# Will this change to a Trainium2 kernel pass its check?

The kernel runs 4 model parts in a row (moonenc, mixerb, ret350, qwenmoe) on the 8 cores of one Trainium2 chip. It is written with Tile and Bass and kept as a source tree under src/, which a build step joins into one file. The check builds it, runs it in the instruction-level simulator with the race detector on, and compares the outputs with a reference. The source before the change passes.

## The change

~~~diff
--- a/src/schedule.py
+++ b/src/schedule.py
@@ -53,7 +53,8 @@
     todo = steps(k, ins, outs)
     for stage in STAGES:
         arena.enter(stage)
-        k.stream.pump(stage)
-        for step in todo.get(stage, ()):
-            step()
+        with tc.nc.named_scope(stage):
+            for step in todo.get(stage, ()):
+                step()
+            k.stream.pump(stage)
 
~~~

## Review

The change moves k.stream.pump(stage) after the steps of each stage and wraps both in a named scope. The first question is what src/schedule.py does around this loop: which stages exist, and what the arena and the stream are.

~~~text
$ cat -n src/schedule.py | sed -n '1,70p'
1	from src.common import consts, rank0
2	from src.common.arena import Arena, Buf
3	from src.common.base import BF16
4	from src.common.kernel import Kernel
5	from src.common.stream import Stream
6	from src.mixerb import channel_mlp, norm, plan as mixer_plan, start as mixer_start, token_mix
7	from src.moonenc import attention, mlp, out_proj, plan as moon_plan, qkv, start as moon_start
8	from src.qwenmoe import attention as qwen_attention, out_proj as qwen_out, plan as qwen_plan, qkv as qwen_qkv, start as qwen_start
9	from src.ret350 import mlp as ret_mlp, out_proj as ret_out, plan as ret_plan, qkvg, retention, start as ret_start
10	STAGES = ["setup", *moon_plan.STAGES, *mixer_plan.STAGES, *ret_plan.STAGES, *qwen_plan.STAGES, "end"]
11	SHARDS = ret_plan.SHARDS | qwen_plan.SHARDS
12	def hand_over_bufs():
13	    return [
14	        Buf("y0", (80, 416), BF16, "mx.norm", "mx.tok"),
15	        Buf("y1", (80, 768), BF16, "mx.chan", "rt.core"),
16	        Buf("y2", (64, 1024), BF16, "rt.mlp", "qw.attn"),
17	        Buf("y0all", (80, 8, 416), BF16, "mx.tok", "mx.chan"),
18	        Buf("y1all", (80, 8, 768), BF16, "rt.core", "rt.out"),
19	        Buf("y2all", (64, 8, 1024), BF16, "qw.attn", "qw.out"),
20	    ]
21	def steps(k, ins, outs):
22	    nc = k.nc
23	    store = lambda i, first, blocks: rank0.store_rows(k, outs[i], k.buf(f"y{i}all")[:], k.buf(f"y{i}")[:], first, blocks)
24	    def setup():
25	        pid = nc.sync.partition_id()
26	        consts.make(k)
27	        moon_start.load_rows(k, pid)
28	        mixer_start.load_rows(k, pid)
29	        moon_start.pads(k)
30	        moon_start.widen(k)
31	    out = {"setup": [setup]}
32	    for i in range(2):
33	        for s, f in (("qkv", qkv.emit), ("attn", attention.emit), ("out", out_proj.emit), ("mlp", mlp.emit)):
34	            out[f"m{i}.{s}"] = [lambda f=f, i=i: f(k, i)]
35	    out["m1.qkv"] += [lambda: ret_start.tables(k), lambda: ret_start.fade(k), lambda: mixer_start.reorder(k)]
36	    out["mx.norm"] = [lambda: nc.scalar.copy(k.buf("y0")[:], k.buf("m.x")[:]), lambda: norm.emit(k)]
37	    out["mx.tok"] = [lambda: token_mix.emit(k), lambda: store(0, 0, 5)]
38	    out["mx.chan"] = [lambda: channel_mlp.emit(k)]
39	    out["rt.qkvg"] = [lambda: qkvg.emit(k)]
40	    out["rt.core"] = [lambda: retention.emit(k), lambda: store(1, 0, 5), lambda: qwen_start.emit(k)]
41	    out["rt.out"] = [lambda: ret_out.emit(k)]
42	    out["rt.mlp"] = [lambda: ret_mlp.emit(k)]
43	    out["qw.qkv"] = [lambda: qwen_qkv.emit(k)]
44	    out["qw.attn"] = [lambda: qwen_attention.emit(k), lambda: store(2, 128, 4)]
45	    out["qw.out"] = [lambda: qwen_out.emit(k)]
46	    return out
47	def run(tc, stack, ins, outs):
48	    bufs = consts.bufs("setup", "end") + hand_over_bufs()
49	    bufs += moon_plan.bufs() + mixer_plan.bufs() + ret_plan.bufs() + qwen_plan.bufs()
50	    loads = moon_plan.loads(ins) + mixer_plan.loads(ins) + ret_plan.loads(ins) + qwen_plan.loads(ins)
51	    arena = Arena(tc, stack, bufs, STAGES)
52	    k = Kernel(tc, ins, outs, arena, Stream(tc.nc, arena, loads))
53	    todo = steps(k, ins, outs)
54	    for stage in STAGES:
55	        arena.enter(stage)
56	        k.stream.pump(stage)
57	        for step in todo.get(stage, ()):
58	            step()
~~~

Lines 54 to 58 of src/schedule.py show the order arena.enter, pump, steps. The Stream class comes from src/common/stream.py. What does pump(stage) issue, and on which queue?

~~~text
$ cat -n src/common/stream.py | sed -n '1,80p'
1	from dataclasses import dataclass
2	@dataclass(frozen=True)
3	class Load:
4	    stage: str
5	    buf: str
6	    index: tuple
7	    src: object
8	class Stream:
9	    def __init__(self, nc, arena, loads):
10	        self.nc, self.arena = nc, arena
11	        self.loads = list(loads)
12	    def pump(self, stage):
13	        for x in self.loads:
14	            if x.stage == stage:
15	                self.nc.sync.dma_start(out=self.arena.get(x.buf)[x.index], in_=x.src)
~~~

The same lines of src/schedule.py show that arena.enter(stage) runs before pump. How does src/common/arena.py place the buffers?

~~~text
$ cat -n src/common/arena.py | sed -n '1,80p'
1	from dataclasses import dataclass
2	from src.common.base import PSUM, nbytes
3	SBUF_BYTES = 205 * 1024
4	BANK_BYTES = 2048
5	BANKS = 8
6	ALIGN = 64
7	@dataclass(frozen=True)
8	class Buf:
9	    name: str
10	    shape: tuple
11	    dtype: object
12	    first: str
13	    last: str
14	    @property
15	    def size(self):
16	        n = nbytes(self.dtype)
17	        for d in self.shape[1:]:
18	            n *= d
19	        return -(-n // ALIGN) * ALIGN
20	def solve(bufs, stages):
21	    at = {s: i for i, s in enumerate(stages)}
22	    placed, offsets = [], {}
23	    for b in sorted(bufs, key=lambda b: (-b.size, at[b.first])):
24	        assert b.name not in offsets and at[b.first] <= at[b.last], b
25	        taken = sorted((o, o + p.size) for o, p in placed if at[p.first] <= at[b.last] and at[b.first] <= at[p.last])
26	        offset = 0
27	        for low, high in taken:
28	            if offset + b.size <= low:
29	                break
30	            offset = max(offset, high)
31	        placed.append((offset, b))
32	        offsets[b.name] = offset
33	    return offsets, max(o + p.size for o, p in placed)
34	class Arena:
35	    def __init__(self, tc, stack, bufs, stages):
36	        self.bufs = {b.name: b for b in bufs}
37	        self.stages = stages
38	        self.offsets, self.used = solve(bufs, stages)
39	        assert self.used <= SBUF_BYTES, f"the plan needs {self.used} of {SBUF_BYTES} bytes"
40	        self.sbuf = stack.enter_context(tc.tile_pool(name="arena", bufs=1))
41	        self.psum = stack.enter_context(tc.tile_pool(name="banks", bufs=1, space=PSUM))
42	        self.stage = stages[0]
43	        self.live, self.count = {}, 0
44	    def enter(self, stage):
45	        self.stage = stage
46	    def get(self, name):
47	        b, at = self.bufs[name], self.stages.index
48	        assert at(b.first) <= at(self.stage) <= at(b.last), f"{name} used in {self.stage}, planned {b.first}..{b.last}"
49	        if name not in self.live:
50	            tag = name.replace(".", "_")
51	            self.live[name] = self.sbuf.tile(list(b.shape), b.dtype, name=tag, tag=tag, offset=self.offsets[name])
52	        return self.live[name]
53	    def bank(self, first, shape, dtype):
54	        self.count += 1
55	        tag = f"bank{first}_{self.count}"
56	        return self.psum.tile(list(shape), dtype, name=tag, tag=tag, offset=first * BANK_BYTES)
~~~

Stream.pump issues nc.sync.dma_start for each load of the stage, and Arena.get allocates a tile lazily at a fixed offset, asserting only first and last stage. Line 35 of src/schedule.py calls ret_start.tables and ret_start.fade in stage m1.qkv. At which stage are the loads in src/ret350/plan.py, and what first and last stage has each ret buffer?

~~~text
$ cat -n src/ret350/plan.py | sed -n '1,80p'
1	from src.common.arena import Buf
2	from src.common.base import BF16, CORES, F32, I32
3	from src.common.norms import SCRATCH
4	from src.common.stream import Load
5	from src.ret350.config import BLOCKS, HALF, HC, HIDDEN, KC, OC, ROWS, TOKENS, WIDTH
6	STAGES = ["rt.qkvg", "rt.core", "rt.out", "rt.mlp"]
7	HEAD_SHARD, HALF_SHARD = ("core_a", "core_b"), ("core_a", "core_b", "hbm")
8	SHARDS = {
9	    "ret350_w_q": (None, HEAD_SHARD),
10	    "ret350_w_k": (None, HEAD_SHARD),
11	    "ret350_w_v": (None, HALF_SHARD),
12	    "ret350_w_g": (None, HALF_SHARD),
13	    "ret350_log_decay": (HEAD_SHARD,),
14	}
15	def bufs():
16	    return [
17	        Buf("rt.x", (ROWS, WIDTH), F32, "rt.qkvg", "rt.mlp"),
18	        Buf("rt.scratch", (ROWS, SCRATCH), F32, "rt.qkvg", "rt.mlp"),
19	        Buf("rt.junk", (ROWS, WIDTH), BF16, "rt.qkvg", "rt.mlp"),
20	        Buf("rt.hn", (ROWS, WIDTH), BF16, "rt.qkvg", "rt.mlp"),
21	        Buf("rt.ga", (128, KC), BF16, "m1.qkv", "rt.qkvg"),
22	        Buf("rt.gm", (128, KC), BF16, "m1.qkv", "rt.mlp"),
23	        Buf("rt.hTm", (128, 2, 16, KC, 2), BF16, "rt.qkvg", "rt.qkvg"),
24	        Buf("rt.hT", (128, 2, CORES, 16 * KC * 2), BF16, "rt.qkvg", "rt.qkvg"),
25	        Buf("rt.wq", (128, KC, 256), BF16, "m1.qkv", "rt.qkvg"),
26	        Buf("rt.wk", (128, KC, 256), BF16, "m1.qkv", "rt.qkvg"),
27	        Buf("rt.wvg", (128, KC, 2 * HALF), BF16, "m1.qkv", "rt.qkvg"),
28	        Buf("rt.tables", (128, 2, 4, 128), BF16, "m1.qkv", "mx.norm"),
29	        Buf("rt.turns", (128, 2, TOKENS), BF16, "m1.qkv", "rt.qkvg"),
30	        Buf("rt.decay16", (128, 1), BF16, "m1.qkv", "mx.norm"),
31	        Buf("rt.decay", (128, 1), F32, "m1.qkv", "mx.norm"),
32	        Buf("rt.gap", (128, TOKENS), I32, "m1.qkv", "mx.norm"),
33	        Buf("rt.fade", (128, 2, TOKENS), F32, "m1.qkv", "rt.core"),
34	        Buf("rt.qT", (128, 2, TOKENS), BF16, "rt.qkvg", "rt.core"),
35	        Buf("rt.kT", (128, 2, TOKENS), BF16, "rt.qkvg", "rt.core"),
36	        Buf("rt.work", (128, 4, TOKENS), F32, "rt.qkvg", "rt.qkvg"),
37	        Buf("rt.v", (128, BLOCKS, HALF), BF16, "rt.qkvg", "rt.core"),
38	        Buf("rt.th", (128, HALF), F32, "rt.qkvg", "rt.qkvg"),
39	        Buf("rt.sg", (128, BLOCKS, HALF), BF16, "rt.qkvg", "rt.core"),
40	        Buf("rt.sgall", (ROWS, CORES, HALF), BF16, "rt.qkvg", "rt.out"),
41	        Buf("rt.pT", (128, BLOCKS, TOKENS), BF16, "rt.core", "rt.core"),
42	        Buf("rt.mix", (128, BLOCKS, HALF), BF16, "rt.core", "rt.core"),
43	        Buf("rt.mixall", (ROWS, CORES, HALF), BF16, "rt.core", "rt.out"),
44	        Buf("rt.y", (ROWS, CORES * HALF), BF16, "rt.out", "rt.out"),
45	        Buf("rt.yT", (128, OC, ROWS), BF16, "rt.out", "rt.out"),
46	        Buf("rt.wo", (128, OC, WIDTH), BF16, "mx.norm", "rt.out"),
47	        Buf("rt.wup", (128, KC, HIDDEN), BF16, "mx.chan", "rt.mlp"),
48	        Buf("rt.hT2", (128, KC, ROWS), BF16, "rt.mlp", "rt.mlp"),
49	        Buf("rt.hidT", (128, HC, ROWS), BF16, "rt.mlp", "rt.mlp"),
50	        Buf("rt.wdown", (128, HC, WIDTH), BF16, "rt.qkvg", "rt.mlp"),
51	    ]
52	def loads(ins):
53	    g = lambda name: ins["ret350_" + name]
54	    whole = (slice(None),)
55	    rows, gain = (lambda w, c: w.rearrange("(p c) n -> p c n", c=c)), (lambda v: v.rearrange("(p c) -> p c", c=KC))
56	    part = lambda a, b: (slice(None), slice(None), slice(a, b))
57	    s = "m1.qkv"
58	    return [
59	        Load(s, "rt.decay16", whole, g("log_decay").partition_broadcast(128)),
60	        Load(s, "rt.tables", (slice(None), 0), g("cos").rearrange("(c p) n -> p c n", p=128)),
61	        Load(s, "rt.tables", (slice(None), 1), g("sin").rearrange("(c p) n -> p c n", p=128)),
62	        Load(s, "rt.ga", whole, gain(g("g_a"))),
63	        Load(s, "rt.gm", whole, gain(g("g_m"))),
64	        Load(s, "rt.wq", whole, rows(g("w_q"), KC)),
65	        Load(s, "rt.wk", whole, rows(g("w_k"), KC)),
66	        Load(s, "rt.wvg", part(0, HALF), rows(g("w_v"), KC)),
67	        Load(s, "rt.wvg", part(HALF, 2 * HALF), rows(g("w_g"), KC)),
68	        Load("mx.norm", "rt.wo", whole, rows(g("w_o"), OC)),
69	        Load("mx.chan", "rt.wup", whole, rows(g("w_up"), KC)),
70	        Load("rt.qkvg", "rt.wdown", whole, g("w_down").rearrange("(c p) n -> p c n", p=128)),
71	    ]
~~~

Lines 57 to 61 of src/ret350/plan.py put rt.decay16 and rt.tables at stage m1.qkv, the stage whose steps on line 35 of src/schedule.py call ret_start.tables and ret_start.fade. Which buffers do the lines of the ret350 start file read and write?

~~~text
$ grep -rnE . src/ret350/start.py
1:from src.common.base import ACT, ALU, BF16
2:from src.ret350.config import TOKENS
3:def tables(k):
4:    nc = k.nc
5:    for i in range(2):
6:        ps = k.bank(7 - i, (128, 4, 128), BF16)
7:        for c in range(4):
8:            nc.tensor.transpose(ps[:, c, :], k.buf("rt.tables")[:, i, c, :], k.buf("ident")[:])
9:        nc.vector.tensor_copy(k.buf("rt.turns")[:, i, :], ps[:].rearrange("p c t -> p (c t)"))
10:def fade(k):
11:    nc = k.nc
12:    nc.vector.tensor_copy(k.buf("rt.decay")[:], k.buf("rt.decay16")[:])
13:    for h in range(2):
14:        gap, out = k.buf("rt.gap"), k.buf("rt.fade")[:, h, :]
15:        place = dict(pattern=[[1, TOKENS]], base=-h, channel_multiplier=-2)
16:        nc.gpsimd.iota(gap[:], **place)
17:        nc.vector.tensor_scalar(out, gap[:], 0.0, None, op0=ALU.max)
18:        nc.scalar.activation(out, out, ACT.Exp, scale=k.buf("rt.decay")[:])
19:        nc.gpsimd.affine_select(out=out, in_=out, compare_op=ALU.is_ge, fill=0.0, **place)
~~~

In stage m1.qkv the transpose on line 8 of src/ret350/start.py and the copy on line 12 now precede the loads of rt.tables and rt.decay16. What do the libraries say about reading a tile before any write?

~~~text
$ grep -rnE '[Uu]ninit|unwritten|never written|not written|before (it|being|any) w|read before|no writer|without.*writ' lib/concourse
(library or docs, not printed)
~~~

The scan for words on unwritten reads covered lib/concourse with many unrelated lines. Which lines of the docs name reading a tile without data, a tile that has no writes, or a missing producer?

~~~text
$ grep -rnE '(no|any|without a|first|missing) (prior |earlier |previous )?(write|writer|producer)\b' docs
(library or docs, not printed)
~~~

The grep over lib/concourse pointed to check_uninitialized_reads at lib/concourse/bass_interp_rust.pyi line 453, on by default and raising. What exactly does it raise on, and does it cover bytes left by another tensor?

~~~text
$ cat -n lib/concourse/bass_interp_rust.pyi | sed -n '440,490p'
(library or docs, not printed)
~~~

The docs grep pointed to docs/trainium-docs/programming-models/02-tile.md line 48 on offsets. What waits does Tile add for overlapping tiles and for a tile that is read before it is written?

~~~text
$ cat -n docs/trainium-docs/programming-models/02-tile.md | sed -n '20,80p'
(library or docs, not printed)
~~~

Line 48 of 02-tile.md ties the wait to a tile's first write; that line does not treat a read before the first write. The interpreter stub names the uninitialised-read check, on by default. Does src/ itself switch this check off, fence the order of the queue by hand, or use manual scheduling that could refuse the new order?

~~~text
$ grep -rnE 'check_uninit|manual_schedule|TileContext|add_dep|semaphore|named_scope|uninit|auto_bufs|rt\.(tables|decay16|decay|turns)' src
src/schedule.py:35:    out["m1.qkv"] += [lambda: ret_start.tables(k), lambda: ret_start.fade(k), lambda: mixer_start.reorder(k)]
src/ret350/start.py:8:            nc.tensor.transpose(ps[:, c, :], k.buf("rt.tables")[:, i, c, :], k.buf("ident")[:])
src/ret350/start.py:9:        nc.vector.tensor_copy(k.buf("rt.turns")[:, i, :], ps[:].rearrange("p c t -> p (c t)"))
src/ret350/start.py:12:    nc.vector.tensor_copy(k.buf("rt.decay")[:], k.buf("rt.decay16")[:])
src/ret350/start.py:18:        nc.scalar.activation(out, out, ACT.Exp, scale=k.buf("rt.decay")[:])
src/ret350/plan.py:28:        Buf("rt.tables", (128, 2, 4, 128), BF16, "m1.qkv", "mx.norm"),
src/ret350/plan.py:29:        Buf("rt.turns", (128, 2, TOKENS), BF16, "m1.qkv", "rt.qkvg"),
src/ret350/plan.py:30:        Buf("rt.decay16", (128, 1), BF16, "m1.qkv", "mx.norm"),
src/ret350/plan.py:31:        Buf("rt.decay", (128, 1), F32, "m1.qkv", "mx.norm"),
src/ret350/plan.py:59:        Load(s, "rt.decay16", whole, g("log_decay").partition_broadcast(128)),
src/ret350/plan.py:60:        Load(s, "rt.tables", (slice(None), 0), g("cos").rearrange("(c p) n -> p c n", p=128)),
src/ret350/plan.py:61:        Load(s, "rt.tables", (slice(None), 1), g("sin").rearrange("(c p) n -> p c n", p=128)),
src/ret350/qkvg.py:27:    cos, sin = k.buf("rt.turns")[:, 0, :], k.buf("rt.turns")[:, 1, :]
~~~

The last grep showed no setting in src/ that switches the uninitialised-read check off, and no writer of rt.tables and rt.decay16 beyond the loads on lines 59 to 61 of src/ret350/plan.py. The remaining doubt is whether a read without writer stops the build. Does a later section of 02-tile.md treat a read placed ahead of its write as unrunnable?

~~~text
$ cat -n docs/trainium-docs/programming-models/02-tile.md | sed -n '180,259p'
(library or docs, not printed)
~~~

That section shows dependencies tracked from the history of tile accesses and slots assigned in the scheduler's stage; it does not say that an early read is refused. The open question is whether the build accepts the reads of rt.tables and rt.decay16 ahead of their loads. What does the check report for them?

## Verdict

1. The change issues Stream.pump(stage) after the steps of a stage. The loads of a stage now follow the steps of that stage in program order.
2. The stage concerned is m1.qkv. Lines 59 to 61 of src/ret350/plan.py load rt.decay16 and rt.tables in m1.qkv. Line 35 of src/schedule.py runs ret_start.tables and ret_start.fade in that stage; lines 8 and 12 of src/ret350/start.py read these tiles. Before, these loads preceded their readers in program order. Now no write of either tile precedes its read.
3. Arena placement: the lifetimes stay the same, and line 48 of 02-tile.md says, of tiles placed by offset, that a first write waits for the last use of each tile that was written there before it. That line names no such wait for a read. The offset of rt.tables was not worked out, so whether its bytes are unwritten or another tensor's stayed open.
4. By the stub of ShadowMemory (lib/concourse/bass_interp_rust.pyi lines 461 to 465), check_uninitialized_reads at its default makes a read of either kind of bytes raise; the switch is off for runs that do not test data values. The grep found no line in src/ that switches it off.
5. Open: the build might stop on a read before the first write, as a deadlock or a refusal. No line read states such a rule, so a bad read is likely.

Forecast: bad read.

## The check

~~~text
tile_stack_moonenc_mixerb_ret350_qwenmoe.py: 40 modules, 1042 lines
E   concourse.bass_interp.WorkerFailure: Worker process crashed during simulation: 1 (exit code 1), 2 (exit code 1), 3 (exit code 1), 4 (exit code 1), 5 (exit code 1), 6 (exit code 1), 7 (exit code 1), 8 (exit code 1)
E   Worker 1 raised RuntimeError: Attempt to read data for sbuf tensor rt_decay16_634 (id: 67) accessed memory that's potentially conflicting with
E     - m0_pT_289 (debug: Some(OpDebugInfo(OpDebugInfoData { op_name: None, tensorizer_id: None, filename: Some("tile_stack_moonenc_mixerb_ret350_qwenmoe.py"), lineno: Some(65), bass_funcname: Some("common_arena__Arena.get"), kernel_name: Some("test_tile_stack_moonenc_mixerb_ret350_qwenmoe:timed_kernel/m0.attn"), 
E    [len(self.mem_ids) = 157]
E   caused by RuntimeError: in instruction I-635: OpDebugInfo(OpDebugInfoData { op_name: None, tensorizer_id: None, filename: Some("tile_stack_moonenc_mixerb_ret350_qwenmoe.py"), lineno: Some(966), bass_funcname: Some("ret350_start__fade"), kernel_name: Some("test_tile_stack_moonenc_mixerb_ret350_qwenmoe:timed_kernel/m1.qkv"), 
E   (The other workers' errors are in this exception's `raised`, and on stderr.)
1 failed
~~~

## Finding the cause

The run named rt_decay16_634 read in fade at m1.qkv on bytes written through m0_pT_289, which fits the late load. Where does src/ read or write the wup, wo, wdown and qw load buffers?

~~~text
$ grep -rnE 'buf\(.*(rt\.w|qw\.|rt\.g|w(up|down|qkv|o)\b|bdown|\.ga|\.gm)' src
src/qwenmoe/start.py:4:    nc, raw, gain, w, work = k.nc, k.buf(f"qw.w{n}raw"), k.buf("qw.ga"), k.buf(f"qw.w{n}"), k.buf("qw.fold")
src/qwenmoe/start.py:21:                nc.tensor.transpose(ps[rows, c, :], k.buf("qw.tables")[:, i, c, :], k.buf("ident")[:])
src/qwenmoe/start.py:22:        nc.vector.tensor_copy(k.buf("qw.turns")[:, i, :], ps[:].rearrange("p c t -> p (c t)"))
src/qwenmoe/start.py:25:    nc.vector.tensor_copy(k.buf("qw.ga")[:], k.buf("qw.ga16")[:])
src/qwenmoe/start.py:29:    mask = k.buf("qw.mask")
src/qwenmoe/attention.py:6:    nc, qT, kT, p = k.nc, k.buf("qw.qT"), k.buf("qw.kT"), k.buf("qw.p")
src/qwenmoe/attention.py:13:        nc.tensor.matmul(ps[:, j, own], lhsT=k.buf("ident")[:], rhs=k.buf("qw.mask")[:], start=False, stop=True, skip_group_check=True)
src/qwenmoe/attention.py:15:        top, total = k.buf("qw.max")[:, i : i + 1], k.buf("qw.sum")[:, i : i + 1]
src/qwenmoe/attention.py:22:    nc, p, pT, v = k.nc, k.buf("qw.p"), k.buf("qw.pT"), k.buf("qw.v")
src/qwenmoe/attention.py:31:    nc.scalar.copy(k.buf("qw.mixT")[:, h], out[:])
src/qwenmoe/attention.py:38:    exchange.gather(k.tc, k.buf("qw.mixall")[:].rearrange("p r h t -> p r (h t)"), flat("qw.mixT"), "R p f -> S p R f")
src/qwenmoe/out_proj.py:7:    nc, mix, y, every = k.nc, k.buf("qw.mixall"), k.buf("qw.y"), k.buf("qw.yall")
src/qwenmoe/out_proj.py:10:        pairs = [(mix[:, c // 2, c % 2, u::BLOCKS], k.buf("qw.wo")[:, c, :]) for c in range(OC)]
src/qwenmoe/out_proj.py:12:        nc.vector.tensor_tensor(y[:, u], k.buf("qw.xcols")[:, u], ps[:], op=ALU.add)
src/qwenmoe/qkv.py:10:    nc, x2 = k.nc, k.buf("qw.x2")
src/qwenmoe/qkv.py:13:    exchange.scatter(k.tc, k.buf("qw.xcols")[:], x2[:], "R (u a) (S c) -> S (R a) u c", a=BLOCK)
src/qwenmoe/qkv.py:15:    nc, hn = k.nc, k.buf("qw.hn")
src/qwenmoe/qkv.py:16:    rms_norm(nc, hn[:], k.buf("y2")[0:ROWS], k.buf("qw.scratch"), k.buf("qw.junk")[:], Y, EPS)
src/qwenmoe/qkv.py:19:    mine = k.buf("qw.hTm")
src/qwenmoe/qkv.py:21:    exchange.gather(k.tc, k.buf("qw.hT")[:].rearrange("p (r a) k -> p r (a k)", r=CORES), mine[:].rearrange("p a k -> p (a k)"), "R p f -> S p R f")
src/qwenmoe/qkv.py:25:    hT = k.buf("qw.hT")
src/qwenmoe/qkv.py:26:    cos, sin = k.buf("qw.turns")[:, 0, :], k.buf("qw.turns")[:, 1, :]
src/qwenmoe/qkv.py:28:        w, b, ps = k.buf(f"qw.w{n}"), k.buf(f"qw.b{n}"), k.bank(j, (128, 2, TOKENS), F32)
src/qwenmoe/qkv.py:32:        out, work = k.buf(f"qw.{n}T"), k.buf("qw.work")
src/qwenmoe/qkv.py:36:        pairs = [(hT[:, 128 * i : 128 * (i + 1), c], k.buf("qw.wv")[:, c, :]) for c in range(KC)]
src/qwenmoe/qkv.py:37:        accumulate(nc, ps[:, i, :], [(ones[0:1, 0:128], k.buf("qw.bv")[:])] + pairs)
src/qwenmoe/qkv.py:38:    nc.scalar.copy(k.buf("qw.v")[:], ps[:])
src/mixerb/channel_mlp.py:16:    up, bup, hidT = k.buf("mx.wup"), k.buf("mx.bup"), k.buf("mx.hidT")
src/mixerb/channel_mlp.py:26:        pairs = [(hidT[:, m, :], k.buf("mx.wdown")[:, m, cols]) for m in range(HC)]
src/mixerb/channel_mlp.py:27:        accumulate(nc, ps[:], [(ones[0:1, 0:ROWS], k.buf("mx.bdown")[:, cols])] + pairs)
src/ret350/start.py:14:        gap, out = k.buf("rt.gap"), k.buf("rt.fade")[:, h, :]
src/ret350/mlp.py:13:    gained(nc, hT[:], ps[:], k.buf("rt.gm")[:])
src/ret350/mlp.py:14:    up = k.buf("rt.wup")
src/ret350/mlp.py:24:        accumulate(nc, ps[:], [(hidT[:, m, :], k.buf("rt.wdown")[:, m, cols]) for m in range(HC)])
src/ret350/out_proj.py:33:        accumulate(nc, ps[:], [(yT[:, c, :], k.buf("rt.wo")[:, c, cols]) for c in range(OC)])
src/ret350/qkvg.py:17:    mine, gain = k.buf("rt.hTm"), k.buf("rt.ga")[:].unsqueeze(2).unsqueeze(3).to_broadcast([128, KC, 2, 16])
src/ret350/qkvg.py:29:        w, banks = k.buf(f"rt.w{name}"), [k.bank(2 * j + s, (128, TOKENS), F32) for s in range(2)]
src/ret350/qkvg.py:32:        out, work = k.buf(f"rt.{name}T"), k.buf("rt.work")
src/ret350/qkvg.py:38:        accumulate(nc, ps[:], [(tokens[:, 128 * b : 128 * (b + 1), c, h], k.buf("rt.wvg")[:, c, :]) for c in range(KC)])
src/moonenc/mlp.py:10:    hT, wup, hidT = k.buf(p + "hT"), k.buf(p + "wup"), k.buf(p + "hidT")
(44 lines in all)
~~~

The setup step also calls consts.make. Which buffers does it read or write?

~~~text
$ grep -rnE . src/common/consts.py
1:from src.common.base import ALU, BF16, F32
2:from src.common.arena import Buf
3:def bufs(first, last):
4:    return [
5:        Buf("ident", (128, 128), BF16, first, last),
6:        Buf("ones", (128, 256), BF16, first, last),
7:    ]
8:def identity(nc, out):
9:    nc.gpsimd.memset(out, 0.0)
10:    nc.gpsimd.affine_select(out=out, in_=out, compare_op=ALU.not_equal, fill=1.0, base=0, pattern=[[-1, out.shape[1]]], channel_multiplier=1)
11:def make(k):
12:    identity(k.nc, k.buf("ident")[:])
13:    k.nc.gpsimd.memset(k.buf("ones")[:], 1.0)
~~~

The steps tables and fade could move one stage later, to m1.attn, where their loads would stand ahead. Who calls k.bank in src/, so that banks 6 and 7 of ret_start.tables can be compared with those of attention and out_proj?

~~~text
$ grep -rnE 'bank\(' src
src/qwenmoe/start.py:17:        ps = k.bank(7, (128, 2, 128), BF16)
src/qwenmoe/attention.py:8:    ps = k.bank(3 + h, (128, 2, TOKENS), F32)
src/qwenmoe/attention.py:23:    ps = k.bank(5 + h, (128, 3, 128), BF16)
src/qwenmoe/attention.py:27:    out = k.bank(h, (128, TOKENS), F32)
src/qwenmoe/out_proj.py:9:        ps = k.bank(2 + u, (128, COLS), F32)
src/qwenmoe/qkv.py:17:    ps = k.bank(7, (128, KC, ROWS), BF16)
src/qwenmoe/qkv.py:28:        w, b, ps = k.buf(f"qw.w{n}"), k.buf(f"qw.b{n}"), k.bank(j, (128, 2, TOKENS), F32)
src/qwenmoe/qkv.py:34:    ps = k.bank(2, (128, 2, COLS), F32)
src/mixerb/channel_mlp.py:13:    ps = k.bank(7, (128, KC, ROWS), BF16)
src/mixerb/channel_mlp.py:18:        ps = k.bank(g % 4, (128, GROUP, ROWS), F32)
src/mixerb/channel_mlp.py:25:        ps = k.bank(4 + j, (ROWS, WIDTH // 2), F32)
src/mixerb/token_mix.py:10:    ps = k.bank(0, (128, TC, PER_CORE), F32)
src/mixerb/token_mix.py:18:        ps = k.bank(1 + g, (ROWS, 4, PER_CORE), F32)
src/ret350/start.py:6:        ps = k.bank(7 - i, (128, 4, 128), BF16)
src/ret350/mlp.py:11:    ps = k.bank(7, (128, KC, ROWS), BF16)
src/ret350/mlp.py:16:        ps = k.bank(2 + g, (128, GROUP, ROWS), F32)
src/ret350/mlp.py:23:        ps = k.bank(4 + j, (ROWS, WIDTH // 2), F32)
src/ret350/out_proj.py:26:        ps = k.bank(6 + j, (128, OC // 2, ROWS), BF16)
src/ret350/out_proj.py:32:        ps = k.bank(j, (ROWS, WIDTH // 2), F32)
src/ret350/retention.py:11:        ps = k.bank(u, (128, TOKENS), F32)
src/ret350/retention.py:16:        ps = k.bank(4 + b, (128, 2, HALF), F32)
src/ret350/qkvg.py:15:    ps = k.bank(7, (128, KC, ROWS), BF16)
src/ret350/qkvg.py:29:        w, banks = k.buf(f"rt.w{name}"), [k.bank(2 * j + s, (128, TOKENS), F32) for s in range(2)]
src/ret350/qkvg.py:37:        ps = k.bank(4 + u, (128, 2 * HALF), F32)
src/common/arena.py:53:    def bank(self, first, shape, dtype):
src/common/kernel.py:8:    def bank(self, first, shape, dtype):
src/common/kernel.py:9:        return self.arena.bank(first, shape, dtype)
src/moonenc/mlp.py:12:        ps = k.bank(1 + g, (128, b - a, ROWS), F32)
src/moonenc/mlp.py:17:    y = k.bank(0, (ROWS, WIDTH), F32)
src/moonenc/attention.py:8:    mix = k.bank(6, (ROWS, HEADS, VPAD), F32)
src/moonenc/attention.py:12:            s = k.bank(2 * half, (ROWS, 2, 512), F32)
src/moonenc/attention.py:16:        ps = k.bank(7, (128, ROWS), BF16)
src/moonenc/attention.py:21:            sT = k.bank(4 + half, (128, BLOCKS, ROWS), F32)
src/moonenc/out_proj.py:8:    ps = k.bank(7, (KP, KC, ROWS), BF16)
src/moonenc/out_proj.py:12:    y = k.bank(0, (ROWS, WIDTH), F32)
src/moonenc/qkv.py:12:    ps = k.bank(7, (KP, KC, ROWS), BF16)
src/moonenc/qkv.py:20:    psv = k.bank(2, (ROWS, WIDTH), F32)
src/moonenc/qkv.py:21:    psqk = [k.bank(j, (ROWS, WIDTH), F32) for j in range(2)]
src/moonenc/qkv.py:31:        ps = k.bank(7, (128, PAIRS, ROWS), BF16)
~~~

The move would also leave rt.fade and rt.turns to be written in m1.attn. Which lines of src/ name rt.fade, rt.turns, rt.gap or rt.decay, and is any of them read before m1.attn ends?

~~~text
$ grep -rnE 'rt\.(fade|turns|gap|decay|tables)' src
src/schedule.py:35:    out["m1.qkv"] += [lambda: ret_start.tables(k), lambda: ret_start.fade(k), lambda: mixer_start.reorder(k)]
src/ret350/start.py:8:            nc.tensor.transpose(ps[:, c, :], k.buf("rt.tables")[:, i, c, :], k.buf("ident")[:])
src/ret350/start.py:9:        nc.vector.tensor_copy(k.buf("rt.turns")[:, i, :], ps[:].rearrange("p c t -> p (c t)"))
src/ret350/start.py:12:    nc.vector.tensor_copy(k.buf("rt.decay")[:], k.buf("rt.decay16")[:])
src/ret350/start.py:14:        gap, out = k.buf("rt.gap"), k.buf("rt.fade")[:, h, :]
src/ret350/start.py:18:        nc.scalar.activation(out, out, ACT.Exp, scale=k.buf("rt.decay")[:])
src/ret350/plan.py:28:        Buf("rt.tables", (128, 2, 4, 128), BF16, "m1.qkv", "mx.norm"),
src/ret350/plan.py:29:        Buf("rt.turns", (128, 2, TOKENS), BF16, "m1.qkv", "rt.qkvg"),
src/ret350/plan.py:30:        Buf("rt.decay16", (128, 1), BF16, "m1.qkv", "mx.norm"),
src/ret350/plan.py:31:        Buf("rt.decay", (128, 1), F32, "m1.qkv", "mx.norm"),
src/ret350/plan.py:32:        Buf("rt.gap", (128, TOKENS), I32, "m1.qkv", "mx.norm"),
src/ret350/plan.py:33:        Buf("rt.fade", (128, 2, TOKENS), F32, "m1.qkv", "rt.core"),
src/ret350/plan.py:59:        Load(s, "rt.decay16", whole, g("log_decay").partition_broadcast(128)),
src/ret350/plan.py:60:        Load(s, "rt.tables", (slice(None), 0), g("cos").rearrange("(c p) n -> p c n", p=128)),
src/ret350/plan.py:61:        Load(s, "rt.tables", (slice(None), 1), g("sin").rearrange("(c p) n -> p c n", p=128)),
src/ret350/retention.py:13:        fade = k.buf("rt.fade")[:, u % 2, 0 : TOKENS - first]
src/ret350/qkvg.py:27:    cos, sin = k.buf("rt.turns")[:, 0, :], k.buf("rt.turns")[:, 1, :]
~~~

The lines of src/ret350/start.py, qkvg.py and retention.py show rt.turns read in qkvg.py and rt.fade in retention.py, which are emitted in rt.qkvg and rt.core; src/moonenc/attention.py takes banks 6 and 7 as ret_start.tables does, and src/moonenc/out_proj.py shares bank 7 with it. Does moving tables and fade to m1.attn, behind the loads of m1.qkv, cure the bad read?

The message names rt_decay16_634, read in ret350_start fade at m1.qkv, where the bytes were last written through m0_pT_289, an m0.attn tile. Line 12 of src/ret350/start.py reads rt.decay16, and line 8 reads rt.tables. Lines 59 to 61 of src/ret350/plan.py load both in m1.qkv, and line 35 of src/schedule.py ran fade and tables in that same stage. The change put k.stream.pump(stage) behind the loop over the steps, so these reads come before the loads in program order. No earlier write of rt.decay16 or rt.tables then stands before these reads, and the read of rt.decay16 finds bytes last written through m0_pT_289.

~~~diff
--- a/src/schedule.py
+++ b/src/schedule.py
@@ -32,7 +32,8 @@
     for i in range(2):
         for s, f in (("qkv", qkv.emit), ("attn", attention.emit), ("out", out_proj.emit), ("mlp", mlp.emit)):
             out[f"m{i}.{s}"] = [lambda f=f, i=i: f(k, i)]
-    out["m1.qkv"] += [lambda: ret_start.tables(k), lambda: ret_start.fade(k), lambda: mixer_start.reorder(k)]
+    out["m1.qkv"] += [lambda: mixer_start.reorder(k)]
+    out["m1.attn"] += [lambda: ret_start.tables(k), lambda: ret_start.fade(k)]
     out["mx.norm"] = [lambda: nc.scalar.copy(k.buf("y0")[:], k.buf("m.x")[:]), lambda: norm.emit(k)]
     out["mx.tok"] = [lambda: token_mix.emit(k), lambda: store(0, 0, 5)]
     out["mx.chan"] = [lambda: channel_mlp.emit(k)]
~~~

The check likely passes. The loads of rt.tables and rt.decay16 at the end of m1.qkv precede their readers in m1.attn, the buffer lifetimes stay as planned, and the readers of rt.turns and rt.fade come in later stages. The bank waits in m1.attn are the residual risk.

~~~text
tile_stack_moonenc_mixerb_ret350_qwenmoe.py: 40 modules, 1043 lines
Relative error of output 0 in the simulator: 4.070e-03
Relative error of output 1 in the simulator: 4.966e-03
Relative error of output 2 in the simulator: 7.353e-03
Relative error of output 3 in the simulator: 8.129e-03
1 passed
~~~

## Why

The change put k.stream.pump(stage) behind the steps in src/schedule.py. In m1.qkv, fade in src/ret350/start.py copies rt.decay16 and tables transposes rt.tables, while src/ret350/plan.py loads both in that same stage, so the changed kernel emitted these reads ahead of their loads. It failed in fade: the read of rt_decay16_634 found bytes last written through m0_pT_289, a tile of m0.attn. Moving tables and fade together to m1.attn, with the pump still behind the steps, passed. The runs do not isolate whether rt.tables alone would also have failed. In these runs the kernel failed with the reads of rt.decay16 and rt.tables emitted ahead of their loads, and passed with them emitted behind: in the same stage before the change, one stage later after the move.

Read before the verdict: src/schedule.py:1-70, src/common/stream.py:1-80, src/common/arena.py:1-80, src/ret350/plan.py:1-80, lib/concourse/bass_interp_rust.pyi:440-490, docs/trainium-docs/programming-models/02-tile.md:20-80, docs/trainium-docs/programming-models/02-tile.md:180-259.
